# Will this change to a Trainium2 kernel pass its check?

The kernel runs 3 model parts in a row (nomic, lumina, bloom560) on the 8 cores of one Trainium2 chip. It is written with Tile and Bass and kept as a source tree under src/, which a build step joins into one file. The check builds it, runs it in the instruction-level simulator with the race detector on, and compares the outputs with a reference. The source before the change passes.

## The change

~~~diff
--- a/src/schedule.py
+++ b/src/schedule.py
@@ -105,7 +105,7 @@
     ex.send("sum2", flat(k.at("l_part0")))
     ex.send_to_first({"y1_0": k.at("l_rows0")[:]})
     with section(k, "lumina_ffn3"):
-        side = both(l_ffn.rows(k, 1), after(9, b_ffn.steps(k)))
+        side = both(l_ffn.rows(k, 1), after(12, l_ffn.rows(k, 2)), after(9, b_ffn.steps(k)))
         l_ffn.hidden(k, 3, side)
         l_ffn.down(k, 3, side)
     ex.send("sum3", flat(k.at("l_part1")))
@@ -113,11 +113,11 @@
         for _ in side:
             pass
     ex.send("b_parts", k.at("b_part")[:])
-    ex.send_to_first({"y1_1": k.at("l_rows1")[:]}, lambda: [store_y1(k, ex, q) for q in range(2)])
+    ex.send_to_first({f"y1_{q}": k.at(f"l_rows{q}")[:] for q in (1, 2)}, lambda: [store_y1(k, ex, q) for q in range(3)])
     with section(k, "lumina_rows3"):
-        for _ in both(l_ffn.rows(k, 2, 2), l_ffn.rows(k, 3, 3)):
+        for _ in l_ffn.rows(k, 3, 3):
             pass
-    ex.send_to_first({f"y1_{q}": k.at(f"l_rows{q}")[:] for q in (2, 3)}, lambda: [store_y1(k, ex, q) for q in (2, 3)])
+    ex.send_to_first({"y1_3": k.at("l_rows3")[:]}, lambda: store_y1(k, ex, 3))
     with section(k, "bloom_final"):
         final.run(k)
     k.nc.scalar.dma_start(k.outs[2][:, :], k.at("b_y2")[:])
~~~

## Review

The diff moves rows 2 (l_ffn.rows(k, 2, 2), now l_ffn.rows(k, 2)) from the section lumina_rows3 into the side generator of lumina_ffn3, and merges the y1_1 and y1_2 sends. Where are rows, l_rows tiles, both, after and store_y1 defined or used in src?

~~~text
$ grep -rnE 'def rows|l_rows|def both|def after|store_y1|send_to_first|l_ffn\b' src
src/schedule.py:13:from src.lumina import ffn as l_ffn
src/schedule.py:58:    ex.send_to_first({"y0": k.at("n_y0")[:].rearrange("p h c -> p (h c)")}, lambda: store_y0(k, ex))
src/schedule.py:77:def after(n, side):
src/schedule.py:81:def both(*sides):
src/schedule.py:86:        l_ffn.take(k)
src/schedule.py:88:        l_ffn.hidden(k, 0, side)
src/schedule.py:89:        l_ffn.down(k, 0, side)
src/schedule.py:94:        l_ffn.hidden(k, 1, side)
src/schedule.py:95:        l_ffn.down(k, 1, side)
src/schedule.py:99:        rows = l_ffn.rows(k, 0)
src/schedule.py:100:        l_ffn.hidden(k, 2, both(side, rows))
src/schedule.py:101:        l_ffn.down(k, 2, both(side, rows))
src/schedule.py:106:    ex.send_to_first({"y1_0": k.at("l_rows0")[:]})
src/schedule.py:108:        side = both(l_ffn.rows(k, 1), after(9, b_ffn.steps(k)))
src/schedule.py:109:        l_ffn.hidden(k, 3, side)
src/schedule.py:110:        l_ffn.down(k, 3, side)
src/schedule.py:116:    ex.send_to_first({"y1_1": k.at("l_rows1")[:]}, lambda: [store_y1(k, ex, q) for q in range(2)])
src/schedule.py:118:        for _ in both(l_ffn.rows(k, 2, 2), l_ffn.rows(k, 3, 3)):
src/schedule.py:120:    ex.send_to_first({f"y1_{q}": k.at(f"l_rows{q}")[:] for q in (2, 3)}, lambda: [store_y1(k, ex, q) for q in (2, 3)])
src/schedule.py:125:        k.nc.scalar.dma_start(quarter(k, q)[0], k.at(f"l_rows{q}")[:])
src/schedule.py:130:def store_y1(k, ex, q):
src/common/plan.py:11:    over = pack(end(kept), ("l_sum0", (128, 8, 384), BF), ("l_rows0", (32, 1536), BF))
src/common/plan.py:28:    rows = {f"l_rows{q}": Buffer(recv2[n].at, [32, 1536], BF) for q, n in ((1, "l_mix"), (2, "b_px"), (3, "b_x16s"))}
src/common/plan.py:38:    l_qkv, l_o, l_ffn = lumina.loads(ins)
src/common/plan.py:39:    return lumina.loads_mod(ins) + n_o + n_ffn[:18] + l_qkv + n_ffn[18:], l_o + l_ffn + bloom.loads(ins)
src/common/exchange.py:30:    def send_to_first(self, sources, store=None):
src/lumina/ffn.py:46:def rows(k, q, pe_bank=None):
src/lumina/ffn.py:78:        ready = k.free[bank] = lane.do([k.t[f"l_yT{q % 2}"]], copy, k.at(f"l_rows{q}")[:, 768 * half : 768 * half + 768], ps)
~~~

The listing put rows at src/lumina/ffn.py:46, the l_rows buffers at src/common/plan.py:11 and 28, send_to_first at src/common/exchange.py:30, and both, after and store_y1 in src/schedule.py. How do both and after interleave the generators, and what stands before and after the changed hunks?

~~~text
$ cat -n src/schedule.py | sed -n '74,136p'
74	    with section(k, "bloom_keys"):
75	        cache.keys(k, range(8, 16), 2, act_only=True)
76	        warm(k, 4, 8)
77	def after(n, side):
78	    for _ in range(n):
79	        yield
80	    yield from side
81	def both(*sides):
82	    while [side for side in sides if next(side, side) is not side]:
83	        yield
84	def lumina_ffn_and_bloom(k, ex):
85	    with section(k, "lumina_ffn0"):
86	        l_ffn.take(k)
87	        side = first.steps(k)
88	        l_ffn.hidden(k, 0, side)
89	        l_ffn.down(k, 0, side)
90	    ex.send("b_part0", k.at("b_part0")[:].rearrange("p b t -> p (b t)"))
91	    ex.send("sum0", flat(k.at("l_part0")))
92	    side = after(8, b_attend.steps(k))
93	    with section(k, "lumina_ffn1"):
94	        l_ffn.hidden(k, 1, side)
95	        l_ffn.down(k, 1, side)
96	    ex.send("sum1", flat(k.at("l_part1")))
97	    ex.next_group()
98	    with section(k, "lumina_ffn2"):
99	        rows = l_ffn.rows(k, 0)
100	        l_ffn.hidden(k, 2, both(side, rows))
101	        l_ffn.down(k, 2, both(side, rows))
102	        for _ in both(side, rows):
103	            pass
104	    ex.send("b_mix", k.at("b_mix")[:])
105	    ex.send("sum2", flat(k.at("l_part0")))
106	    ex.send_to_first({"y1_0": k.at("l_rows0")[:]})
107	    with section(k, "lumina_ffn3"):
108	        side = both(l_ffn.rows(k, 1), after(9, b_ffn.steps(k)))
109	        l_ffn.hidden(k, 3, side)
110	        l_ffn.down(k, 3, side)
111	    ex.send("sum3", flat(k.at("l_part1")))
112	    with section(k, "bloom_parts"):
113	        for _ in side:
114	            pass
115	    ex.send("b_parts", k.at("b_part")[:])
116	    ex.send_to_first({"y1_1": k.at("l_rows1")[:]}, lambda: [store_y1(k, ex, q) for q in range(2)])
117	    with section(k, "lumina_rows3"):
118	        for _ in both(l_ffn.rows(k, 2, 2), l_ffn.rows(k, 3, 3)):
119	            pass
120	    ex.send_to_first({f"y1_{q}": k.at(f"l_rows{q}")[:] for q in (2, 3)}, lambda: [store_y1(k, ex, q) for q in (2, 3)])
121	    with section(k, "bloom_final"):
122	        final.run(k)
123	    k.nc.scalar.dma_start(k.outs[2][:, :], k.at("b_y2")[:])
124	    for q in range(4):
125	        k.nc.scalar.dma_start(quarter(k, q)[0], k.at(f"l_rows{q}")[:])
126	def flat(part):
127	    return part[:].rearrange("p r b j -> p r (b j)")
128	def quarter(k, q):
129	    return k.outs[1][:, :].rearrange("(h r j) c -> h r j c", h=2, r=8)[q // 2, :, q % 2 * 32 : q % 2 * 32 + 32, :]
130	def store_y1(k, ex, q):
131	    k.nc.sync.dma_start(quarter(k, q)[1:], ex.outs[f"y1_{q}"].rearrange("(r j) c -> r j c", r=8)[1:])
132	def store_own_y0(k):
133	    out, y0 = k.outs[0], k.at("n_y0")
134	    for h in range(2):
135	        k.nc.scalar.dma_start(out[256 + 512 * h : 320 + 512 * h, :], y0[0:64, h, :])
136	        k.nc.scalar.dma_start(out[128 * h : 128 * h + 16, :], y0[64:80, h, :])
~~~

These lines showed that both advances each generator once per step and after delays by a number of yields; the old code ran rows 2 only after the b_parts send at line 115, with a third argument 2. What do hidden, down and rows in src/lumina/ffn.py do with banks, tiles, waits and that third argument?

~~~text
$ cat -n src/lumina/ffn.py | sed -n '1,80p'
1	from src.common.names import ADD, BF, MUL, TANH
2	from src.lumina.config import FB, KB
3	from src.lumina.mod import mod
4	def take(k):
5	    units = {n: [k.stream.take(f"l_{n}", *([None] if n == "down" else [])) for _ in range(3)] for n in ("gate", "up", "down")}
6	    k.t["l_units"] = units
7	    k.t["l_gate"], k.t["l_up"] = (lambda b, f, n=n: units[n][b // 4][:, b % 4, f * 128 : f * 128 + 128] for n in ("gate", "up"))
8	    k.t["l_down"] = lambda b, o: units["down"][o // 4][:, b, o % 4 * 128 : o % 4 * 128 + 128]
9	def hidden(k, q, side):
10	    nc, pe, act, dve = k.nc, k.pe, k.act, k.dve
11	    x, hid = k.at(f"l_h2_{q}")[:].rearrange("p r (b j) -> p b r j", b=KB), k.at(f"l_hid{q % 2}")
12	    act_free = k.t.get(f"l_hid_free{q % 2}")
13	    for f in range(FB):
14	        i = f % 2
15	        banks, done = (4 + i, 6 + i), []
16	        tanh, silu = k.at(f"l_tanh{i}"), k.at(f"l_silu{i}")
17	        for bank, w in zip(banks, (k.t["l_gate"], k.t["l_up"])):
18	            ps = k.bank(bank)[:, 0:256]
19	            pe.wait(k.free[bank])
20	            for b in range(KB):
21	                inst = nc.tensor.matmul(ps, w(b, f), x[:, b], start=b == 0, stop=b == KB - 1)
22	            done.append(pe.tick(inst))
23	            if bank == banks[0]:
24	                t = act.do([done[0], k.t.get(f"l_tanh{i}")], nc.scalar.activation, tanh[:], ps, TANH, scale=0.5)
25	                s = k.free[bank] = k.t[f"l_tanh{i}"] = dve.do([t], nc.vector.scalar_tensor_tensor, silu[:], tanh[:], 1.0, ps, ADD, MUL)
26	            next(side, None)
27	        if (q, f) == (3, FB - 1):
28	            for unit in k.t["l_units"]["gate"] + k.t["l_units"]["up"]:
29	                k.stream.release(unit, done[1])
30	        k.free[banks[1]] = k.t["l_hid"] = dve.do([s, done[1], act_free], nc.vector.scalar_tensor_tensor, hid[:, f, :], silu[:], 0.5, ps, MUL, MUL)
31	def down(k, q, side):
32	    nc, pe, act = k.nc, k.pe, k.act
33	    part, hid = k.at(f"l_part{q % 2}"), k.at(f"l_hid{q % 2}")
34	    pe.wait(k.t["l_hid"], *(unit.ready for unit in k.t["l_units"]["down"]))
35	    for o in range(0, KB, 2):
36	        bank = 4 + o // 2 % 4
37	        pe.wait(k.free[bank])
38	        for i in range(2):
39	            for b in range(FB):
40	                inst = nc.tensor.matmul(k.bank(bank)[:, 256 * i : 256 * i + 256], k.t["l_down"](b, o + i), hid[:, b, :], start=b == 0, stop=b == FB - 1)
41	        done = pe.tick(inst)
42	        src = k.bank(bank).rearrange("p (o r j) -> p o r j", o=2, r=8)
43	        k.free[bank] = act.do([done], nc.scalar.copy, part[:, :, o : o + 2, :].rearrange("p r o j -> p o r j"), src)
44	        next(side, None)
45	    k.t[f"l_hid_free{q % 2}"] = done
46	def rows(k, q, pe_bank=None):
47	    nc, pe, act, dve = k.nc, k.pe, k.act, k.dve
48	    parts, yT, x = k.at(f"l_sum{q}"), k.at(f"l_yT{q % 2}"), k.at("l_res")[:, :, 32 * q : 32 * q + 32]
49	    bank = pe_bank or 3
50	    if pe_bank:
51	        total = k.bank(bank)[:, 0:384]
52	        pe.wait(k.free[bank])
53	        for r in range(8):
54	            inst = nc.tensor.matmul(total, k.ident, parts[:, r, :], start=r == 0, stop=r == 7)
55	        done = pe.tick(inst)
56	    else:
57	        s = k.at("l_s")
58	        total = s[:, 0, :]
59	        for n in range(4):
60	            dve.do([], nc.vector.tensor_tensor, s[:, n, :], parts[:, n, :], parts[:, n + 4, :], ADD)
61	            yield
62	        for n, m in ((0, 2), (1, 3), (0, 1)):
63	            done = dve.do([dve.now], nc.vector.tensor_tensor, s[:, n, :], s[:, n, :], s[:, m, :], ADD)
64	            yield
65	    gate = mod(k, 5).unsqueeze(2).to_broadcast([128, KB, 32])
66	    k.free[bank] = done = dve.do([done, k.free[bank], k.t.get(f"l_y{q % 2}")], nc.vector.tensor_tensor, k.at(f"l_y{q % 2}")[:], total.rearrange("p (b j) -> p b j", b=KB), gate, MUL)
67	    yield
68	    ready = k.t[f"l_y{q % 2}"] = dve.do([done, k.t.get(f"l_yT{q % 2}")], nc.vector.tensor_tensor, yT[:], k.at(f"l_y{q % 2}")[:], x, ADD)
69	    yield
70	    for half in range(2):
71	        yield
72	        ps = k.bank(bank, BF)[0:32, 0:768]
73	        pe.wait(ready, k.free[bank])
74	        for i in range(6):
75	            inst = nc.tensor.transpose(ps[:, 128 * i : 128 * i + 128], yT[:, 6 * half + i, :], k.ident)
76	        lane, copy = (act, nc.scalar.copy) if half else (dve, nc.vector.tensor_copy)
77	        k.t[f"l_yT{q % 2}"] = pe.tick(inst)
78	        ready = k.free[bank] = lane.do([k.t[f"l_yT{q % 2}"]], copy, k.at(f"l_rows{q}")[:, 768 * half : 768 * half + 768], ps)
~~~

The earlier listing put the l_rows buffers at src/common/plan.py:11 and 28, where l_rows2 shares the address of a recv2 entry named b_px. Where is each placed, and which other buffers lie at the same bytes?

~~~text
$ cat -n src/common/plan.py | sed -n '1,50p'
1	from src.bloom import plan as bloom
2	from src.common.arena import SLAB, Buffer, end, pack
3	from src.common.names import BF, F32
4	from src.lumina import plan as lumina
5	from src.nomic import plan as nomic
6	SLOTS, KEPT = 28, range(10, 21)
7	def whole():
8	    const = pack(0, ("ident", (128, 128), BF), ("ones", (128, 128), BF), ("rows", (128, 128), BF), ("table", (128, 128), F32), ("eps", (128, 2), F32))
9	    kept = lumina.persist(end(const))
10	    folded = lumina.folded(end(kept))
11	    over = pack(end(kept), ("l_sum0", (128, 8, 384), BF), ("l_rows0", (32, 1536), BF))
12	    recv1 = pack(end(folded), ("l_zs", (128, 8, 768), BF), ("n_recv", (96, 8, 160), BF))
13	    recv2 = pack(
14	        end(folded), ("b_x16s", (128, 8, 128), F32), ("b_px", (128, 8, 128), F32), ("b_every", (128, 8, 16), BF), ("l_mix", (128, 8, 192), BF), ("b_parts", (128, 8, 128), F32),
15	    )
16	    heads = pack(
17	        max(end(recv1), end(recv2)), ("qT", (128, 3, 1024), BF), ("kT", (128, 3, 1280), BF), ("v", (128, 10, 3, 65), BF),
18	        *((f"{n}{i}", s, t) for i in range(2) for n, s, t in (("part", (128, 4, 3), F32), ("negm", (128, 4), BF), ("recip", (128, 4), F32))),
19	    )
20	    ring = pack(SLAB - SLOTS * 4096, *((f"ring{i}", (128, 2048), BF) for i in range(SLOTS)))
21	    first = nomic.work(end(heads))
22	    second = lumina.work(heads["qT"].at, end(heads))
23	    low = bloom.persist(end(second))
24	    third = {**bloom.work(end(low))}
25	    sum1 = pack(end(third), ("l_sum1", (128, 8, 384), BF))
26	    h = pack(ring[f"ring{KEPT.stop}"].at, ("l_recv", (128, 8, 192), BF), *((f"l_h2_{q}", (128, 8, 384), BF) for q in range(4)))
27	    n_w = {"n_w": Buffer(folded["l_w"].at, [128, 3, 6, 192], BF)}
28	    rows = {f"l_rows{q}": Buffer(recv2[n].at, [32, 1536], BF) for q, n in ((1, "l_mix"), (2, "b_px"), (3, "b_x16s"))}
29	    late = {f"l_sum{q}": Buffer(h[f"l_h2_{q - 2}"].at, [128, 8, 384], BF) for q in (2, 3)}
30	    assert end(over) <= end(folded) and end(first) <= ring["ring0"].at and end(h) <= SLAB
31	    assert end(sum1) <= ring[f"ring{KEPT.start}"].at, f"{end(sum1)} past slot {KEPT.start} at {ring[f'ring{KEPT.start}'].at}"
32	    parts = [const, kept, folded, over, recv1, recv2, heads, first, second, low, third, sum1, ring, h, late, n_w, rows]
33	    out = {name: b for part in parts for name, b in part.items()}
34	    assert sum(map(len, parts)) == len(out), "two buffers of one name"
35	    return out
36	def loads(ins):
37	    n_o, n_ffn = nomic.loads(ins)
38	    l_qkv, l_o, l_ffn = lumina.loads(ins)
39	    return lumina.loads_mod(ins) + n_o + n_ffn[:18] + l_qkv + n_ffn[18:], l_o + l_ffn + bloom.loads(ins)
~~~

In src/lumina/ffn.py rows 2 now takes the path at lines 57-64, whose dve.do list is empty at line 60, shares l_s and bank 3, and starts at step 13 after the 11 yields of rows 1; src/common/plan.py:28 puts l_rows2 on b_px. Open: arrival of l_sum2, readers of b_px, bank 3. What waits do send and send_to_first in src/common/exchange.py place?

~~~text
$ cat -n src/common/exchange.py | sed -n '1,70p'
1	from contextlib import ExitStack
2	from concourse.libnrt import PhysicalAddress, get_dma_mask_from_physical, logical_to_physical_core_id
3	from concourse.mybir import EngineType
4	CORES = 8
5	ARMS = 256
6	ALL = [list(range(CORES))]
7	GATHER, SCATTER = ("R p c -> S p R c", "repeat"), ("R p s f -> s p R f", "rearrange")
8	FIRST = ("to core 0", None)
9	GROUPS = (
10	    {"mod": ("l_mod", GATHER), "n_mix": ("n_recv", SCATTER), "z": ("l_zs", GATHER), "y0": ("y0_rows", FIRST)},
11	    {"l_mix": ("l_recv", SCATTER), "x16": ("b_x16s", GATHER), **{f"h2_{q}": (f"l_h2_{q}", GATHER) for q in range(4)},
12	     "b_part0": ("b_px", GATHER), "sum0": ("l_sum0", SCATTER), "sum1": ("l_sum1", SCATTER)},
13	    {"b_mix": ("b_every", GATHER), "b_parts": ("b_parts", GATHER), "sum2": ("l_sum2", SCATTER), "sum3": ("l_sum3", SCATTER),
14	     **{f"y1_{q}": (f"y1_rows{q}", FIRST) for q in range(4)}},
15	)
16	class Exchange:
17	    def __init__(self, k, dram):
18	        self.k, self.dram, self.stack, self.group = k, dram, ExitStack(), -1
19	    def next_group(self):
20	        self.stack.close()
21	        self.group += 1
22	        self.transfers = GROUPS[self.group]
23	        self.outs = {name: self.dram[buf][:, :] if buf in self.dram else self.k.at(buf)[:] for name, (buf, _) in self.transfers.items()}
24	        self.cc = self.stack.enter_context(self.k.tc.collective(replica_groups=ALL, shared_outs=list(self.outs.values()), sems=len(self.outs)))
25	    def send(self, name, src):
26	        pattern, form = self.transfers[name][1]
27	        out, sem = self._out_and_sem(name)
28	        inc = self.cc.remote_dma_broadcast_einops(out, src, remote_sem=sem, **{form: pattern})
29	        self.cc.wait_inc(sem, inc, acquire=[out])
30	    def send_to_first(self, sources, store=None):
31	        for arm in self.k.tc.SwitchCoreId([EngineType.Pool, EngineType.SP], n=ARMS):
32	            rank = arm.logical % CORES
33	            for name, src in sources.items():
34	                (out, sem), n, to = self._out_and_sem(name), src.shape[0], _address(arm, 0)
35	                if rank == 0:
36	                    self.cc.wait_inc(sem, sum(_mask(arm, r).bit_count() for r in range(1, CORES)), acquire=[out])
37	                else:
38	                    self.cc.remote_dma(out[n * rank : n * rank + n, :], src, remote_sem=sem, pid=to.pnc, routing_id=to.rid, dma_engine_mask=_mask(arm, rank))
39	            if rank == 0 and store:
40	                store()
41	    def _out_and_sem(self, name):
42	        return self.outs[name], self.cc.sems[list(self.transfers).index(name)]
43	    def close(self):
44	        self.stack.close()
45	def _physical(arm, rank):
46	    return logical_to_physical_core_id(arm.logical - arm.logical % CORES + rank, int(arm) // 128)
47	def _address(arm, rank):
48	    return PhysicalAddress.from_phys(_physical(arm, rank))
49	def _mask(arm, rank):
50	    return get_dma_mask_from_physical(_physical(arm, rank), _physical(arm, 0))
~~~

In src/common/exchange.py lines 27-29 and 33-38 each name has its own semaphore by index, so merging y1_1 with y1_2 shares no count; wait_inc acquires the received tile. Group two receives b_part0 into b_px, the bytes of l_rows2. src/common/plan.py:22 gives lumina.work the address of qT and the end of heads. Where does src/lumina/plan.py put l_s, l_yT0 and l_y0, and what lies there too?

~~~text
$ cat -n src/lumina/plan.py | sed -n '1,60p'
1	from src.common.arena import end, pack
2	from src.common.names import BF, F32
3	from src.common.stream import matrix
4	from src.lumina.config import KB, KT, OWN
5	def persist(at):
6	    return pack(
7	        at, ("l_cond", (128, 2, 12), F32), ("l_c12", (128, 12), BF), ("l_own", (128, 9), F32), ("l_mod", (128, 8, 9), F32), ("l_scale", (128, 2, 12), F32),
8	        ("l_shift", (128, 12), BF), ("l_xT", (128, 6, OWN), BF), ("l_ln", (128, OWN), F32), ("l_r", (128, OWN), F32),
9	    )
10	def folded(at):
11	    return pack(at, ("l_w", (128, 6, 576), BF), ("l_wt", (128, 576), F32), ("l_bias", (128, 576), BF), ("l_ones", (128, 128), BF))
12	def work(heads, at):
13	    front = pack(
14	        at, ("l_c6", (128, 6, OWN), F32), ("l_sq6", (128, 6, OWN), BF), ("l_z", (128, 6, OWN), BF),
15	        ("l_cos", (128, KT, 32), BF), ("l_sin", (128, KT, 32), BF), ("l_gain", (128, 2, 64), BF), ("l_tabs", (128, 2, 2, KT, 64), BF),
16	        *((f"l_{n}{i}", s, t) for i in range(2) for n, s, t in (
17	            ("raw", (128, 6, 64), BF), ("ra", (128, 6, 64), BF), ("rb", (128, 6, 64), BF), ("rot", (128, 6, 64), BF),
18	            ("sqh", (128, 6, 64), BF), ("ss", (128, 6), F32), ("lnh", (128, 6), F32), ("rs", (128, 6), F32))),
19	    )
20	    attn = pack(at, ("l_pT0", (128, KT, 512), BF), ("l_pT1", (128, KT, 512), BF), ("b_keys", (128, 16, 2, 4, 64), BF))
21	    tail = pack(
22	        heads, ("l_res", (128, KB, OWN), F32), *((f"l_h{q}", (128, KB, 32), BF) for q in range(4)), ("l_c", (128, KB, OWN), F32),
23	        *((f"l_{n}{i}", (128, 256), F32) for i in range(2) for n in ("tanh", "silu")), *((f"l_hid{i}", (128, 4, 256), BF) for i in range(2)),
24	    )
25	    over = {**pack(tail["l_tanh0"].at, ("l_mT", (128, KB, OWN), BF), ("l_sq", (128, KB, OWN), BF)), **pack(tail["l_h0"].at, ("l_xb", (128, KB, OWN), BF))}
26	    assert tail["l_hid1"].end <= attn["b_keys"].at and tail["l_res"].end <= at
27	    down = pack(attn["b_keys"].at, *((f"l_part{i}", (128, 8, KB, 32), BF) for i in range(2)))
28	    last = pack(tail["l_c"].at, ("l_y0", (128, KB, 32), F32), ("l_y1", (128, KB, 32), F32), ("l_yT0", (128, KB, 32), BF), ("l_yT1", (128, KB, 32), BF))
29	    sums = pack(tail["l_hid1"].end, ("l_s", (128, 4, KB * 32), F32))
30	    return {**front, **attn, **tail, **over, **down, **last, **sums}
31	def loads_mod(ins):
32	    w = ins["lumina_w_mod"]
33	    return [("l_wmod", (128, 4, 384), [(0, w[u * 512 : u * 512 + 512, c * 384 : c * 384 + 384])]) for c in range(3) for u in range(3)]
34	def loads(ins):
35	    qkv = []
36	    for u in range(4):
37	        rows = slice(u * 384, u * 384 + 384)
38	        qkv.append(("l_qkv", (128, 3, 576), [(192 * i, ins[f"lumina_w_{n}"][rows, :]) for i, n in enumerate("kqv")]))
39	    ffn = [unit for n in ("gate", "up", "down") for unit in matrix(f"l_{n}", ins[f"lumina_w_{n}"], 4, 512)]
40	    return qkv, matrix("l_o", ins["lumina_w_o"], 4, 512), ffn
~~~

src/common/plan.py:28 makes l_rows2 a view of the b_px bytes, and src/schedule.py:116 now sends it before the lumina_rows3 section. Which lines of src read or write b_px, b_x16s, l_s, or take bank 3 through free or bank, and which files name PSUM banks for the Bloom steps?

~~~text
$ grep -rnE 'b_px|b_x16s|"l_s"|l_yT|l_y\{|bank\(|free\[|banks? =|l_sum' src
src/bloom/first.py:9:    ps = [k.bank(i)[:, 0:64].rearrange("p (f t) -> p f t", f=FB) for i in range(2)]
src/bloom/first.py:11:        pe.wait(k.free[i])
src/bloom/first.py:20:    silu = k.free[0] = dve.do([tanh], nc.vector.scalar_tensor_tensor, s, t, 1.0, ps[0], ADD, MUL)
src/bloom/first.py:21:    hid = k.free[1] = dve.do([silu], nc.vector.scalar_tensor_tensor, k.at("b_hid")[:], s, 0.5, ps[1], MUL, MUL)
src/bloom/first.py:23:    out = k.bank(2)[:, 0:128].rearrange("p (b t) -> p b t", b=KB)
src/bloom/first.py:24:    pe.wait(hid, k.free[2], *(unit.ready for unit in k.t["l_units"]["down"][:2]))
src/bloom/first.py:30:    k.free[2] = dve.do([pe.tick(inst)], nc.vector.tensor_copy, k.at("b_part0")[:], out)
src/bloom/first.py:34:    done = dve.do([], nc.vector.tensor_reduce, flat, k.at("b_px")[:].rearrange("p r c -> p c r"), X, ADD)
src/bloom/first.py:37:    res = k.at("b_x16s")[:, 0, :].rearrange("p (b t) -> p b t", b=KB)
src/bloom/final.py:9:    ps = k.bank(0, BF)[0:16, 0:1024]
src/bloom/final.py:10:    pe.wait(done, k.free[0])
src/bloom/final.py:13:    k.free[0] = dve.do([pe.tick(inst)], nc.vector.tensor_copy, k.at("b_y2")[:], ps)
src/bloom/setup.py:16:    ps = k.bank(bank)[0:32, 0:1]
src/bloom/setup.py:17:    done = pe.do([picked, k.t["b_small"], k.free[bank]], nc.tensor.matmul, ps, sel[:], k.at("b_slope")[:], start=True, stop=True)
src/bloom/setup.py:18:    k.free[bank] = done = dve.do([done], nc.vector.tensor_scalar, neg[:], ps, -1.0, None, MUL)
src/bloom/ffn.py:6:    ps = k.bank(bank)[:, 0 : nb * 16].rearrange("p (b t) -> p b t", b=nb)
src/bloom/ffn.py:7:    k.pe.wait(k.free[bank], *ready)
src/bloom/ffn.py:25:    k.free[0] = done = dve.do([done], nc.vector.tensor_tensor, x1[:], y, k.at("b_x")[:], ADD)
src/bloom/ffn.py:36:    k.free[1] = done = dve.do([done], nc.vector.tensor_tensor, pre, u, k.vec("bloom560_b_up").unsqueeze(2).to_broadcast([128, 4, 16]), ADD)
src/bloom/ffn.py:48:    k.free[0] = k.dve.do([done], k.nc.vector.tensor_copy, k.at("b_part")[:].rearrange("p (b t) -> p b t", b=KB), y)
src/bloom/cache.py:17:        ps = k.bank(at, BF)[:, 0:512].rearrange("p (j c) -> p j c", j=4)
src/bloom/cache.py:18:        pe.wait(k.free[at], k.t["b_keys"])
src/bloom/cache.py:24:        k.free[at] = lane.do([done], copy, k.at("b_kT")[:, b, :, :], ps)
src/bloom/attend.py:8:    acc = k.bank(0)[:, 0:32].rearrange("p (n t) -> p n t", n=2)
src/bloom/attend.py:9:    pe.wait(hT, k.free[0])
src/bloom/attend.py:19:    k.t["b_q"] = k.free[0] = dve.do([], nc.vector.tensor_scalar, k.at("b_kn")[:], acc[:, 1, :], k.vec("bloom560_b_k"), None, ADD)
src/bloom/attend.py:21:    acc = k.bank(1)[0:32, 0:128]
src/bloom/attend.py:22:    pe.do([k.free[1], k.t["b_small"], wide], nc.tensor.matmul, acc, k.ones[0:1, 0:32], k.at("b_bv")[:], start=True, stop=False)
src/bloom/attend.py:27:    k.t["b_vn"] = k.free[1] = act.do([done], nc.scalar.copy, k.at("b_vn")[:], acc)
src/bloom/attend.py:31:    s, sn = k.bank(2)[0:32, :], k.bank(1)[0:32, 0:1]
src/bloom/attend.py:32:    pe.wait(k.t["b_q"], k.free[2], k.free[1])
src/bloom/attend.py:42:    k.free[2] = k.free[1] = done = dve.do([], nc.vector.tensor_scalar, sc[:, 512:513], sn, 0.125, None, MUL)
src/bloom/attend.py:52:    tp = k.bank(0, BF)[:, 0:128].rearrange("p (j r) -> p j r", j=4)
src/bloom/attend.py:53:    pe.wait(k.t["b_pn"], k.free[0])
src/bloom/attend.py:56:    k.free[0] = turned = act.do([pe.tick(inst)], nc.scalar.copy, pT[:], tp)
src/bloom/attend.py:60:    o = k.bank(1)[:, 0:32]
src/bloom/attend.py:61:    pe.do([diag, k.t["b_vn"], k.free[1]], nc.tensor.matmul, o, k.at("b_vn")[:], k.at("b_diag")[:], start=True, stop=False, skip_group_check=True)
src/bloom/attend.py:71:        k.free[1] = dve.do([], nc.vector.tensor_copy, k.at("b_mix")[rows, :], o[rows, h::2])
src/common/norm.py:6:        self.banks = banks
src/common/norm.py:7:        self.sum, self.var = (k.bank(b)[:, 0:width] for b in banks)
(143 lines in all)
~~~

src/lumina/plan.py:28-29 places l_y0, l_yT0 and l_s; rows 0 uses all three, while rows 1 shares l_s but uses l_y1 and l_yT1; b_px is named in the printed part at src/bloom/first.py:34, on DVE, though 143 lines were cut to 40. Open: bank 3 against src/bloom/ffn.py, whose line 6 takes a bank argument. Which banks does it take, and does it yield while one is live?

~~~text
$ cat -n src/bloom/ffn.py | sed -n '1,60p'
1	from src.bloom.config import KB
2	from src.bloom.norm import norm
3	from src.common.linear import Weights, project
4	from src.common.names import ADD, BF, MUL, TANH
5	def product(k, name, units, bank, rhs, nk, nb, ready):
6	    ps = k.bank(bank)[:, 0 : nb * 16].rearrange("p (b t) -> p b t", b=nb)
7	    k.pe.wait(k.free[bank], *ready)
8	    per = nb // units
9	    for u in range(units):
10	        w = Weights(k, name, 1, nk, per * 128)
11	        w.take()
12	        for i in range(per):
13	            inst = project(k, ps[:, u * per + i, :], w, i * 128, rhs, nk)
14	            if nk * (i + 1) == 16 and i + 1 < per:
15	                yield
16	        done = k.pe.tick(inst)
17	        w.release(done)
18	        if u + 1 < units:
19	            yield
20	    k.t[name] = ps, done
21	def oproj(k):
22	    nc, dve = k.nc, k.dve
23	    yield from product(k, "b_o", 4, 0, lambda i: k.at("b_every")[:, i, :], 8, KB, [])
24	    (y, done), x1 = k.t["b_o"], k.at("b_x1")
25	    k.free[0] = done = dve.do([done], nc.vector.tensor_tensor, x1[:], y, k.at("b_x")[:], ADD)
26	    done = dve.do([done], nc.vector.tensor_tensor, x1[:], x1[:], k.vec("bloom560_b_o").unsqueeze(2).to_broadcast([128, KB, 16]), ADD)
27	    cast = k.act.do([done], nc.scalar.copy, k.at("b_xb")[:], x1[:])
28	    yield
29	    yield
30	    yield from norm(k, x1, k.at("b_xb"), cast, "g_m", "b_m")
31	def hidden(k):
32	    nc, dve, act = k.nc, k.dve, k.act
33	    yield from product(k, "b_up", 2, 1, lambda i: k.at("b_hT")[:, i, :], 8, 4, [k.t["b_hT"]])
34	    u, done = k.t["b_up"]
35	    pre, cube, t = (k.at(n)[:] for n in ("b_pre", "b_cube", "b_tanh"))
36	    k.free[1] = done = dve.do([done], nc.vector.tensor_tensor, pre, u, k.vec("bloom560_b_up").unsqueeze(2).to_broadcast([128, 4, 16]), ADD)
37	    done = dve.do([done], nc.vector.tensor_tensor, cube, pre, pre, MUL)
38	    done = dve.do([done], nc.vector.tensor_scalar, cube, cube, 0.044715, 1.0, MUL, ADD)
39	    done = dve.do([done], nc.vector.tensor_tensor, cube, cube, pre, MUL)
40	    done = act.do([done], nc.scalar.activation, t, cube, TANH, scale=0.7978845608028654)
41	    done = dve.do([done], nc.vector.scalar_tensor_tensor, t, t, 1.0, pre, ADD, MUL)
42	    k.t["b_hid"] = dve.do([done], nc.vector.tensor_scalar, k.at("b_hid")[:], t, 0.5, None, MUL)
43	    yield
44	    yield
45	def down(k):
46	    yield from product(k, "b_down", 2, 0, lambda i: k.at("b_hid")[:, i, :], 4, KB, [k.t["b_hid"]])
47	    y, done = k.t["b_down"]
48	    k.free[0] = k.dve.do([done], k.nc.vector.tensor_copy, k.at("b_part")[:].rearrange("p (b t) -> p b t", b=KB), y)
49	def steps(k):
50	    yield from oproj(k)
51	    yield from hidden(k)
52	    yield from down(k)
~~~

Each of these sections is opened by section(k, name) in src/schedule.py, and rows 2 now seems to straddle lumina_ffn3 and bloom_parts. Where is section defined, and where are wait, tick, do and now of an engine lane, and FB and KB set?

~~~text
$ grep -rnE 'def section|def wait|def tick|def do\b|def now|def at\(|tile_critical|^FB|^KB|FB, |KB, .*=|KB =' src
src/bloom/config.py:17:KB = D // 128
src/common/section.py:3:def section(k, name):
src/common/section.py:5:    with k.tc.tile_critical(name=name, done=done):
src/common/arena.py:26:    def at(self, name):
src/common/lanes.py:5:    def tick(self, inst):
src/common/lanes.py:9:    def wait(self, *tickets):
src/common/lanes.py:15:    def do(self, tickets, call, *args, **kw):
src/common/lanes.py:19:    def now(self):
src/common/lanes.py:24:    def tick(self, inst):
src/common/linear.py:8:    def at(self, b, col):
src/nomic/config.py:8:KB = D // 128
src/nomic/config.py:9:FB = FF // 128
src/nomic/plan.py:4:from src.nomic.config import FB, KB, KT, OWN, QT
src/nomic/plan.py:15:        ("n_hid", (128, FB, OWN), BF), *((f"n_{n}{i}", (128, 3, OWN), F32) for i in range(2) for n in ("tanh", "silu")),
src/nomic/ffn.py:6:from src.nomic.config import EPS, FB, KB, OWN
src/nomic/ffn.py:11:    ffn = SwiGLU(k, "n", xb, k.t["n_xb"], Weights(k, "n_gate", 3, 2, 1024), Weights(k, "n_up", 3, 2, 1024), KB, FB, OWN, GROUP)
src/nomic/ffn.py:12:    for f in range(0, FB, GROUP):
src/lumina/config.py:13:KB = D // 128
src/lumina/config.py:14:FB = 4
src/lumina/ffn.py:2:from src.lumina.config import FB, KB
~~~

src/bloom/ffn.py takes banks 0 and 1 in product and hands the rest to norm at line 30, so those lines alone do not rule out bank 3; section is at src/common/section.py:3 and the lanes at src/common/lanes.py. What does lanes.py in src/common hold between sections?

~~~text
$ grep -rnE '^.*(def |return|wait|tick|sem|done|with |self\.|k\.tc).*$' src/common/lanes.py
2:    def __init__(self, tc, engine, name):
3:        self.engine, self.name = engine, name
4:        self.sem, self.count, self.seen = tc.alloc_semaphore(name), 0, {}
5:    def tick(self, inst):
6:        inst.then_inc(self.sem, 1)
7:        self.count += 1
8:        return self, self.count
9:    def wait(self, *tickets):
10:        for ticket in tickets:
11:            source, count = ticket or (self, 0)
12:            if self.seen.get(source.name, 0) < count:
13:                self.engine.wait_ge(source.sem, count)
14:                self.seen[source.name] = count
15:    def do(self, tickets, call, *args, **kw):
16:        self.wait(*tickets)
17:        return self.tick(call(*args, **kw))
19:    def now(self):
20:        return self, self.count
22:    def __init__(self, tc, name):
23:        self.sem, self.name, self.count = tc.alloc_semaphore(name), name, 0
24:    def tick(self, inst):
25:        inst.then_inc(self.sem, 16)
26:        self.count += 16
27:        return self, self.count
~~~

src/common/section.py:5 shows that a section is a tile_critical with a done argument, and src/bloom/ffn.py:2 and 30 show that the side steps also run norm from src/bloom/norm.py. Which PSUM bank does norm take, and does it hold it across a yield while rows 2 transposes into bank 3?

~~~text
$ cat -n src/bloom/norm.py | sed -n '1,45p'
1	from src.bloom.config import EPS, KB
2	from src.common.names import ADD, MUL
3	from src.common.norm import Norm
4	def norm(k, x, xb, ready, gain, bias):
5	    nc, dve = k.nc, k.dve
6	    spread = lambda ap: ap.unsqueeze(2).to_broadcast([128, KB, 16])
7	    n = Norm(k, x, k.at("b_c"), k.at("b_sq"), k.at("b_ln")[:], k.at("b_r")[:], KB, 16, KB, EPS, (1, 2))
8	    for b in range(KB):
9	        n.add(b, xb[:, b, :], ready)
10	    n.deviations(ready)
11	    yield
12	    yield
13	    n.squares_of(0)
14	    t, hT = k.at("b_t"), k.at("b_hT")
15	    done = dve.do([n.centered[0]], nc.vector.tensor_tensor, t[:], n.c[:], spread(k.vec("bloom560_" + gain)), MUL)
16	    k.nc.scalar.preload_act_table_set(k.EXP_LN)
17	    r = n.rstd()
18	    done = dve.do([done, r], nc.vector.tensor_tensor, t[:], t[:], n.r.unsqueeze(1).to_broadcast([128, KB, 16]), MUL)
19	    k.t["b_hT"] = dve.do([done], nc.vector.tensor_tensor, hT[:], t[:], spread(k.vec("bloom560_" + bias)), ADD)
20	    for _ in range(3):
21	        yield
~~~

src/bloom/norm.py:7 hands banks 1 and 2 to Norm, and with banks 0 and 1 in src/bloom/ffn.py that leaves bank 3 to rows; lanes.py keeps counters and seen values that only grow. The cut listing left b_px open, and section.py:5 was not read whole. Does a grep over src show a later b_px user, and what do the tile_critical and tc lines show?

~~~text
$ grep -rnE 'b_px|tile_critical|acquire=|done=done|k\.tc\.|tc\.(tile|alloc|collective)|def end|max\(|range\(8\) ?:|in self\.lanes|k\.lanes' src
src/bloom/first.py:34:    done = dve.do([], nc.vector.tensor_reduce, flat, k.at("b_px")[:].rearrange("p r c -> p c r"), X, ADD)
src/bloom/attend.py:11:        for b in range(8):
src/bloom/attend.py:23:    for b in range(8):
src/bloom/attend.py:29:def softmax(k):
src/bloom/attend.py:77:    yield from softmax(k)
src/schedule.py:41:        heads.clear_max(k)
src/common/section.py:5:    with k.tc.tile_critical(name=name, done=done):
src/common/arena.py:18:def end(plan):
src/common/arena.py:19:    return max(b.end for b in plan.values())
src/common/core.py:11:        self.mark = tc.alloc_semaphore("mark")
src/common/lanes.py:4:        self.sem, self.count, self.seen = tc.alloc_semaphore(name), 0, {}
src/common/lanes.py:23:        self.sem, self.name, self.count = tc.alloc_semaphore(name), name, 0
src/common/plan.py:14:        end(folded), ("b_x16s", (128, 8, 128), F32), ("b_px", (128, 8, 128), F32), ("b_every", (128, 8, 16), BF), ("l_mix", (128, 8, 192), BF), ("b_parts", (128, 8, 128), F32),
src/common/plan.py:17:        max(end(recv1), end(recv2)), ("qT", (128, 3, 1024), BF), ("kT", (128, 3, 1280), BF), ("v", (128, 10, 3, 65), BF),
src/common/plan.py:28:    rows = {f"l_rows{q}": Buffer(recv2[n].at, [32, 1536], BF) for q, n in ((1, "l_mix"), (2, "b_px"), (3, "b_x16s"))}
src/common/exchange.py:12:     "b_part0": ("b_px", GATHER), "sum0": ("l_sum0", SCATTER), "sum1": ("l_sum1", SCATTER)},
src/common/exchange.py:24:        self.cc = self.stack.enter_context(self.k.tc.collective(replica_groups=ALL, shared_outs=list(self.outs.values()), sems=len(self.outs)))
src/common/exchange.py:29:        self.cc.wait_inc(sem, inc, acquire=[out])
src/common/exchange.py:31:        for arm in self.k.tc.SwitchCoreId([EngineType.Pool, EngineType.SP], n=ARMS):
src/common/exchange.py:36:                    self.cc.wait_inc(sem, sum(_mask(arm, r).bit_count() for r in range(1, CORES)), acquire=[out])
src/common/heads.py:8:def clear_max(k):
src/lumina/ffn.py:53:        for r in range(8):
~~~

The grep showed src/bloom/first.py:34 as the one named reader of b_px by that string, end as a maximum at src/common/arena.py:18-19, and section as a tile_critical; what its done argument holds and the caller of first.py:34 were not shown. No line found lets rows 2 lose a wait. Does the check confirm that the changed kernel passes?

## Verdict

1. The change starts rows 2 in the last steps of down 3, on the DVE sum path instead of PE bank 2, and sends y1_1 with y1_2.
2. Scratch: rows 1 has 11 yields (src/lumina/ffn.py:57-71) and ends on step 12; after(12) starts rows 2 on step 13, so l_s and bank 3 are not interleaved. Lines 66, 68 and 73 wait on bank 3, l_y0 and l_yT0.
3. Bank 3: src/bloom/ffn.py:23, 33, 46 and src/bloom/norm.py:7 use banks 0, 1 and 2; src/lumina/ffn.py:15 and 36 use 4 to 7.
4. l_rows2 lies on b_px (src/common/plan.py:28). Its named reader is DVE at src/bloom/first.py:34; the steps made at src/schedule.py:92 are drained at line 102. That this reader belongs to them is likely, not read.
5. l_sum2 lies on l_h2_0. Its send at src/schedule.py:105 precedes lumina_ffn3, and wait_inc acquires it (src/common/exchange.py:29). That tile_critical waits for it is likely; the library was not read, so this weighs most.
6. Semaphores: each name has its own index (src/common/exchange.py:42), so the merged send mixes no counts. On core 0 the wait_inc calls for both stand before store(); the old code sent such a pair for y1_2 and y1_3.
7. Sums: rows 0 and 1 take the same DVE path. The kernel likely passes.

Forecast: passes.

## The check

~~~text
tile_stack_nomic_lumina_bloom560.py: 45 modules, 1606 lines
Relative error of output 0 in the simulator: 3.199e-03
Relative error of output 1 in the simulator: 3.839e-03
Relative error of output 2 in the simulator: 5.302e-03
1 passed
~~~

## What the pass rests on

The check passed, with relative errors up to 5.302e-03. Its lines do not show why. The delay after(12) at src/schedule.py:108 keeps rows 2 off l_s while rows 1 sums there, and src/lumina/ffn.py:60 writes l_s with an empty ticket list. What do the pages say of overlapping writes on one engine without a wait?

~~~text
$ grep -rnE '(same engine|same-engine|in.order|pipelin|RaceCondition|race detect)' docs
(library or docs, not printed)
~~~

The grep pointed to docs/trainium-docs/engines/02-vector-engine.md, lines 325-354 among others. Taking after(12) away leaves rows 1 and rows 2 overwriting l_s in turn. Which overlapping pairs of two Vector instructions does the detector report there?

~~~text
$ cat -n docs/trainium-docs/engines/02-vector-engine.md | sed -n '322,358p'
(library or docs, not printed)
~~~

Lines 325 to 355 of 02-vector-engine.md showed the hang rule, whose pairs the detector reports, and no rule of the detector for an unwaited overwrite. Without the delay, line 66 of src/lumina/ffn.py for rows 1 would read l_s after an unwaited write by rows 2. What does lib say of how RaceCondition treats same-engine pairs?

~~~text
$ grep -rnE 'RaceCondition|[Rr]ace detector|same[- ]engine (RAW|WAR|WAW|read|write|order)|(RAW|WAW|WAR) (on|between|hazard|race)' lib/concourse
(library or docs, not printed)
~~~

The grep pointed to lib/concourse/race_detector.pyi:41-54 and 141, where exception names and a docstring stand, without yet giving a rule for two Vector instructions. What do its lines around 55 to 134 say of an unwaited read, or of an unwaited overwrite, on the same engine?

~~~text
$ cat -n lib/concourse/race_detector.pyi | sed -n '55,134p'
(library or docs, not printed)
~~~

Lines 55-134 of race_detector.pyi showed no rule for two instructions of one engine, so whether the detector names the pair stays open. The delay at src/schedule.py:108 is what keeps rows 1 and rows 2 apart on l_s. How does the check end when that delay alone is taken away?

after(12) at src/schedule.py:108 starts rows 2 only after rows 1 has finished with l_s. Without it both generators step together: rows 2 overwrites each partial sum of rows 1, and its (0, 1) sum of src/lumina/ffn.py:63 writes s[:, 0] on DVE on step 7, just after that of rows 1. Line 66 of rows 1 on step 8 waits for the ticket of its own sum, which is older, so nothing waits for the last write of the bytes it reads. The detector should likely report that read.

~~~diff
--- a/src/schedule.py
+++ b/src/schedule.py
@@ -105,7 +105,7 @@
     ex.send("sum2", flat(k.at("l_part0")))
     ex.send_to_first({"y1_0": k.at("l_rows0")[:]})
     with section(k, "lumina_ffn3"):
-        side = both(l_ffn.rows(k, 1), after(12, l_ffn.rows(k, 2)), after(9, b_ffn.steps(k)))
+        side = both(l_ffn.rows(k, 1), l_ffn.rows(k, 2), after(9, b_ffn.steps(k)))
         l_ffn.hidden(k, 3, side)
         l_ffn.down(k, 3, side)
     ex.send("sum3", flat(k.at("l_part1")))
~~~

Data race: a RaceCondition on DVE in lumina_ffn3, likely at the read of l_s at src/lumina/ffn.py:66 for rows 1 against the unwaited write by rows 2 at line 63.

~~~text
tile_stack_nomic_lumina_bloom560.py: 45 modules, 1606 lines
E   concourse.bass_interp.WorkerRaceCondition: Worker process crashed during simulation: 3 (exit code 1), 4 (exit code 1), 5 (exit code 1), 6 (exit code 1), 7 (exit code 1), 8 (exit code 1)
E   Worker 3 raised bass_rust.RaceCondition: Single-core race (core 2)
E   WRITE(timed_kernel/l_s_5247) without proper synchronization with prior op WRITE(timed_kernel/l_s_5247) which is DVE instruction #434, but this WRITE is only synchronized with DVE instructions through #432.
E   Prior Instruction I-5889 : DVE TensorTensor wait:S[DMAHOSTGEN2_88]>=64 out=[dt.float32@timed_kernel/l_s_5247_set:[[1536, 128], [1, 384]]] in=[dt.bfloat16@timed_kernel/l_sum1_3296_set:[[3072, 128], [1, 384]], dt.bfloat16@timed_kernel/l_sum1_3296_set+1536:[[3072, 128], [1, 384]]] op=AluOpType.add  update:S[dve]++1 layer=timed_kernel
E   Current Instruction I-5890 : DVE TensorTensor wait:S[DMAHOSTGEN1_88]>=80 out=[dt.float32@timed_kernel/l_s_5247_set:[[1536, 128], [1, 384]]] in=[dt.bfloat16@timed_kernel/l_sum2_5193_set:[[3072, 128], [1, 384]], dt.bfloat16@timed_kernel/l_sum2_5193_set+1536:[[3072, 128], [1, 384]]] op=AluOpType.add  update:S[dve]++1 layer=timed_kernel
E   Prior WRITE AP: PhysicalAccessPattern(ap=[[1536, 128], [1, 384]], offset=0, dtype=dt.float32, dynamic_ap_info=None, memref='timed_kernel/l_s_5247', memsetref='timed_kernel/l_s_5247_set', shape_register=None, bass_ap=None)
E   Current WRITE AP: PhysicalAccessPattern(ap=[[1536, 128], [1, 384]], offset=0, dtype=dt.float32, dynamic_ap_info=None, memref='timed_kernel/l_s_5247', memsetref='timed_kernel/l_s_5247_set', shape_register=None, bass_ap=None)
E   Shadow view of prior WRITE:2320
E   Shadow view of current WRITE:2320
E   Prior Instruction Traceback:
E     File "test_sim_stack_nomic_lumina_bloom560.py", line 1161, in test_tile_stack_nomic_lumina_bloom560
E       _rtest()
E     File "test_sim_stack_nomic_lumina_bloom560.py", line 867, in test_tile_stack_nomic_lumina_bloom560
E       _ret = tile_stack_nomic_lumina_bloom560_kernel(tc, ins, outs)
E     File "src/main.py:8, in tile_stack_nomic_lumina_bloom560_kernel
E       schedule__run(tc, ins, outs)
E     File "src/schedule.py:153, in schedule__run
E       schedule__lumina_ffn_and_bloom(k, ex)
E     File "src/schedule.py:109, in schedule__lumina_ffn_and_bloom
E       lumina_ffn__hidden(k, 3, side)
E     File "src/lumina/ffn.py:26, in lumina_ffn__hidden
E       next(side, None)
E     File "src/schedule.py:82, in schedule__both
E       while [side for side in sides if next(side, side) is not side]:
E     File "src/lumina/ffn.py:60, in lumina_ffn__rows
E       dve.do([], nc.vector.tensor_tensor, s[:, n, :], parts[:, n, :], parts[:, n + 4, :], common_names__ADD)
E     File "src/common/lanes.py:17, in do
E       return self.tick(call(*args, **kw))
E   Current Instruction Traceback:
E     File "test_sim_stack_nomic_lumina_bloom560.py", line 1161, in test_tile_stack_nomic_lumina_bloom560
E       _rtest()
E     File "test_sim_stack_nomic_lumina_bloom560.py", line 867, in test_tile_stack_nomic_lumina_bloom560
E       _ret = tile_stack_nomic_lumina_bloom560_kernel(tc, ins, outs)
E     File "src/main.py:8, in tile_stack_nomic_lumina_bloom560_kernel
E       schedule__run(tc, ins, outs)
E     File "src/schedule.py:153, in schedule__run
E       schedule__lumina_ffn_and_bloom(k, ex)
E     File "src/schedule.py:109, in schedule__lumina_ffn_and_bloom
E       lumina_ffn__hidden(k, 3, side)
E     File "src/lumina/ffn.py:26, in lumina_ffn__hidden
...
E     File "src/common/lanes.py:17, in do
E       return self.tick(call(*args, **kw))
E   caused by RuntimeError: in instruction I-5890: OpDebugInfo(OpDebugInfoData { op_name: None, tensorizer_id: None, filename: Some("tile_stack_nomic_lumina_bloom560.py"), lineno: Some(61), bass_funcname: Some("common_lanes__Lane.do"), kernel_name: Some("test_tile_stack_nomic_lumina_bloom560:timed_kernel"), 
E   (The other workers' errors are in this exception's `raised`, and on stderr.)
1 failed
~~~

## Why

In src/schedule.py:108, after(12) holds rows 2 until step 13, while rows 1, with 11 yields (src/lumina/ffn.py:57-71), ends on step 12. By then DVE has waited for the l_s writes of rows 1 (lines 60 and 63) and for its last read there (line 66). The changed kernel passed; with that delay alone removed, the check raised a RaceCondition on DVE over l_s. The runs do not isolate l_sum2's arrival, the b_px reuse by l_rows2, or bank 3.

The removal's forecast slipped on the place: the printed pair was two line 60 writes, of l_sum1 and then l_sum2 data, not a read at line 66.

In these runs l_s held where one generator was done with it before the next began, and failed where rows 2 overwrote a sum of rows 1 with no wait on that write.

Read before the verdict: src/schedule.py:74-136, src/lumina/ffn.py:1-80, src/common/plan.py:1-50, src/common/exchange.py:1-70, src/lumina/plan.py:1-60, src/bloom/ffn.py:1-60, src/bloom/norm.py:1-45.
